# Will this change to a Trainium2 kernel pass its check?

The kernel runs 3 model parts in a row (bertl, mixerl, mpt1b) on the 8 cores of one Trainium2 chip. It is written with Tile and Bass and kept as a source tree under src/, which a build step joins into one file. The check builds it, runs it in the instruction-level simulator with the race detector on, and compares the outputs with a reference. The source before the change passes.

## The change

~~~diff
--- a/src/bertl/attention.py
+++ b/src/bertl/attention.py
@@ -29,7 +29,7 @@
         pt = self.k.arena.sb(f"pt{odd}", [P, TT, BLOCK], BF16)
         self.heads[head] = MixHead(self.k, pt, self.values.v, head, self.mix, odd)
         return weight_units(self.k, self.bufs, pair, odd, pt, banks)
-    def run(self):
+    def run(self, begin):
         k, arena = self.k, self.k.arena
         self.mix = arena.sb("mix", [P, TT, HEADS * 64], BF16)
         three = Banks(arena, [0, 2, 4])
@@ -46,17 +46,18 @@
         two = Banks(arena, [4, 6])
         units = self._weights(1, two)
         emit(*units[:2])
-        second.place(0, 2)
-        second.place(1, 3)
+        second.place(0, 0)
+        second.place(1, 1)
         weave(units[2:], self.heads[0].units())
         weave(self._weights(2, two), self.heads[1].units())
+        begin()
         units = self._weights(3, two)
         emit(*units[:2])
         mixT = arena.sb("mixT", [P, PAIRS, CORES, RUN], BF16)
-        transpose_mix(k, self.mix, mixT, 0, 2)
+        transpose_mix(k, self.mix, mixT, 0, 1)
         weave(units[2:], self.heads[2].units())
         emit(*self.heads[3].units())
-        transpose_mix(k, self.mix, mixT, 1, 3)
+        transpose_mix(k, self.mix, mixT, 1, 0)
         self.own = arena.sb("mixA", [P, CORES, PAIRS, RUN], BF16)
         releases = [mixerl_tokens.receive_channels(k), *ffn.receive(k)]
         k.exchange.opened.wait(k.nc.gpsimd)
--- a/src/bertl/layer.py
+++ b/src/bertl/layer.py
@@ -13,14 +13,16 @@
     k.consts.scale_columns("bq", PAIRS, SCALE)
     attention.projections()
     mpt1b_norm.prepare(k)
-    attention.run()
-    parts = proj.begin(k)
-    k.consts.make_table(1, 3)
-    k.rows.spread(("gm0", "bm0", "gt", "bt"), Banks(k.arena, (0, 1, 2)))
-    hT, rest = proj.run(k, attention, parts)
+    kept = proj.Part(k, "kept", (2, 3), (0, 1))
+    attention.run(kept.begin)
+    k.consts.make_table(1, 4)
+    k.warm.run(13, 5)
+    hT, rest = proj.run(k, attention, kept)
     ffn = Ffn(k, hT)
     ffn.up_kept(0)
     ffn.share_rest(rest)
+    k.rows.spread(("gm0", "bm0", "gt", "bt"), Banks(k.arena, (0, 1)))
+    k.warm.run(6, 1)
     ffn.up_kept(1)
     mixerl_tokens.load(k)
     k.stream.issue(6)
--- a/src/bertl/plan.py
+++ b/src/bertl/plan.py
@@ -26,8 +26,8 @@
     Buf("hid_rest", 2 * UNIT_TILES * REST * 2, "b.up", "b.rest"),
     Buf("back_rest", KT * REST * 2, "b.up", "m.up"),
     *(Buf(f"{n}_rest", KT * REST * 2, "b.late", "m.up") for n in ("forth", "zT")),
-    *(Buf(n, D * 2, "b.proj", "m.up") for n in ("gm0", "bm0")),
-    Buf("packed_rows", 5 * D * 2, "b.load", "b.proj"),
+    *(Buf(n, D * 2, "b.up", "m.up") for n in ("gm0", "bm0")),
+    Buf("packed_rows", 5 * D * 2, "b.load", "b.up"),
     Buf("y_kept", D * 2, "b.out", "m.up"),
     Buf("y_rest", D * 2, "m.up", "m.down"),
 ]
--- a/src/bertl/proj.py
+++ b/src/bertl/proj.py
@@ -8,11 +8,11 @@
 class Part:
     def __init__(self, k, name, banks, places):
         self.k, self.name, self.places = k, name, places
-        self.rows = {"kept": KEPT, "rest": REST}[name]
+        self.rows, self.banks = {"kept": KEPT, "rest": REST}[name], banks
         self.stats = RowStats(k, self.rows, 2)
-        self.ps = [k.arena.ps(b, [P, CHUNK], F32, "o") for b in banks]
     def begin(self):
         k, rows, x = self.k, self.rows, self.k.take(f"x_{self.name}")
+        self.ps = [k.arena.ps(b, [P, CHUNK], F32, "o") for b in self.banks]
         for ps, cols in zip(self.ps, HALVES):
             k.nc.tensor.matmul(ps[:rows], lhsT=k.consts.ones[0:1, :rows], rhs=k.rows.single("bo", cols), start=True, stop=False)
             k.nc.tensor.matmul(ps[:rows], lhsT=k.consts.ident[:rows, :rows], rhs=x[:rows, cols], start=False, stop=False)
@@ -28,17 +28,13 @@
         self.stats.normalize_act(self.n[: self.rows, HALVES[1]], self.ps[1][: self.rows])
     def to_features(self, out):
         to_features(self.k, out, self.n, self.rows, self.places, "ga", "ba")
-def begin(k):
-    parts = [Part(k, "kept", (4, 5), (0, 1)), Part(k, "rest", (6, 7), (2, 3))]
-    for part in parts:
-        part.begin()
-    return parts
-def run(k, attention, parts):
+def run(k, attention, kept):
     w = [k.stream.take("wo0.0"), k.stream.take("wo0.1")]
-    kept, rest = parts
+    rest = Part(k, "rest", (6, 7), (4, 5))
     mix_kept, mix_rest = attention.spread()
     kept.project(mix_kept, w)
     kept.normalize()
+    rest.begin()
     rest.project(mix_rest, w)
     hT = k.arena.sb("hT_kept", [P, KT, KEPT], BF16)
     kept.to_features(hT)
--- a/src/common/rows.py
+++ b/src/common/rows.py
@@ -15,7 +15,6 @@
             for h in range(2):
                 cols, ps = slice(h * CHUNK, (h + 1) * CHUNK), banks.tile([P, CHUNK], F32, "row")
                 nc.tensor.matmul(ps[:], lhsT=self.k.consts.ones[0:1, :], rhs=self.packed[:, i, cols], start=True, stop=True)
-                self.k.warm.run(1, 3)
                 if h:
                     nc.scalar.copy(out=tile[:, cols], in_=ps[:])
                 else:
--- a/src/mixerl/channels.py
+++ b/src/mixerl/channels.py
@@ -30,6 +30,7 @@
     w = [k.stream.take(f"cup{u}.{a}") for u in range(2) for a in range(2)]
     shared.up(0, w, "cup", banks[:4])
     fillers[0]()
+    k.warm.run(8, 2)
     shared.up(1, w, "cup", banks)
     fillers[1]()
     k.stream.free(4)
--- a/src/mixerl/plan.py
+++ b/src/mixerl/plan.py
@@ -4,7 +4,7 @@
 from src.common.stream import Load
 from src.common.tokens import KEPT, KEPT_PIECES, rows_of_all
 BUFS = [
-    *(Buf(n, D * 2, "b.proj", "m.norm") for n in ("gt", "bt")),
+    *(Buf(n, D * 2, "b.up", "m.norm") for n in ("gt", "bt")),
     Buf("btd", 2, "b.up", "m.join"),
     Buf("wtd", 4 * 768 * 2, "b.up", "b.down"),
     Buf("wtd_own", 4 * 768 * 2, "b.down", "m.tokens"),
~~~

## Review

The diff moves the begin call of the kept projection into Attention.run in src/bertl/attention.py and changes bank numbers of place and transpose_mix. This read asks which PSUM banks are in use by each step around that hunk, and in which order they are issued.

~~~text
$ cat -n src/bertl/attention.py | sed -n '1,80p'
1	from src.bertl import ffn
2	from src.bertl.config import HEADS, PAIRS, TT
3	from src.bertl.mix import MixHead, transpose_mix
4	from src.bertl.qkv import Values, project_qk, qk_buffers, transpose_x
5	from src.bertl.scores import Maxima, weight_units
6	from src.common.arena import Banks
7	from src.common.dims import BF16, CORES, KT, P
8	from src.common.order import emit, weave
9	from src.common.tokens import BLOCK, KEPT, REST, RUN
10	from src.mixerl import tokens as mixerl_tokens
11	class Attention:
12	    def __init__(self, k):
13	        self.k, self.bufs, self.values = k, qk_buffers(k), Values(k)
14	        self.single, self.heads = Banks(k.arena, [6, 7]), {}
15	    def transposes(self):
16	        self.xT = transpose_x(self.k, self.k.take("xs"), Banks(self.k.arena, [2, 3, 4, 5]))
17	    def projections(self):
18	        take = self.k.stream.take
19	        self.w = {"k": take("wk"), "q": take("wq"), "v": take("wv")}
20	        for name in "kq":
21	            for i in range(2):
22	                self._project(name, 0, i, True)
23	    def _project(self, name, pair, i, both=False):
24	        project_qk(self.k, self.xT, self.w[name], self.bufs, pair, name, i, self.single, both)
25	    def _values(self, *tiles):
26	        return [lambda t=t: self.values.tile(self.xT, self.w["v"], t, self.single) for t in tiles]
27	    def _weights(self, head, banks):
28	        pair, odd = divmod(head, 2)
29	        pt = self.k.arena.sb(f"pt{odd}", [P, TT, BLOCK], BF16)
30	        self.heads[head] = MixHead(self.k, pt, self.values.v, head, self.mix, odd)
31	        return weight_units(self.k, self.bufs, pair, odd, pt, banks)
32	    def run(self):
33	        k, arena = self.k, self.k.arena
34	        self.mix = arena.sb("mix", [P, TT, HEADS * 64], BF16)
35	        three = Banks(arena, [0, 2, 4])
36	        first, second = (Maxima(k, self.bufs, pair, three) for pair in range(PAIRS))
37	        fillers = [lambda name=name, i=i: self._project(name, 1, i) for name in "kq" for i in range(2)]
38	        weave([lambda t=t: first.tile(t) for t in range(TT)], fillers + self._values(0, 1))
39	        first.negate()
40	        second.tile(0)
41	        emit(*self._values(2), lambda: first.place(0, 0), lambda: first.place(1, 1), *self._values(3, 4))
42	        weave(self._weights(0, Banks(arena, [6])), [lambda t=t: second.tile(t) for t in range(1, TT)])
43	        k.stream.free(3)
44	        k.exchange.open()
45	        second.negate()
46	        two = Banks(arena, [4, 6])
47	        units = self._weights(1, two)
48	        emit(*units[:2])
49	        second.place(0, 2)
50	        second.place(1, 3)
51	        weave(units[2:], self.heads[0].units())
52	        weave(self._weights(2, two), self.heads[1].units())
53	        units = self._weights(3, two)
54	        emit(*units[:2])
55	        mixT = arena.sb("mixT", [P, PAIRS, CORES, RUN], BF16)
56	        transpose_mix(k, self.mix, mixT, 0, 2)
57	        weave(units[2:], self.heads[2].units())
58	        emit(*self.heads[3].units())
59	        transpose_mix(k, self.mix, mixT, 1, 3)
60	        self.own = arena.sb("mixA", [P, CORES, PAIRS, RUN], BF16)
61	        releases = [mixerl_tokens.receive_channels(k), *ffn.receive(k)]
62	        k.exchange.opened.wait(k.nc.gpsimd)
63	        self.arrival = k.exchange.all_to_all((self.own, self.own[:]), (mixT, mixT[:]), "R p k S c -> S p R k c", releases)
64	    def spread(self):
65	        nc, arena = self.k.nc, self.k.arena
66	        kept, rest = arena.sb("mixK", [P, KT, KEPT], BF16), arena.sb("mixR", [P, KT, REST], BF16)
67	        at = self.own[:].rearrange("p (b g) k c -> p b (g k) c", b=2)
68	        self.arrival.wait(nc.vector, nc.scalar)
69	        nc.vector.tensor_copy(out=kept[:, :, :RUN], in_=at[:, 0])
70	        nc.vector.tensor_copy(out=kept[:, :, RUN:], in_=at[:, 1, :, : KEPT - RUN])
71	        nc.scalar.copy(out=rest[:], in_=at[:, 1, :, KEPT - RUN :])
72	        return kept, rest
~~~

Lines 46 to 59 showed bank numbers 4 and 6 for the weights, 2 and 3 for the old second.place and transpose_mix; the banks of MixHead are not shown there. From the import on line 3, this read asks which PSUM banks MixHead takes through its last argument odd, and how transpose_mix uses its last argument.

~~~text
$ cat -n src/bertl/mix.py | sed -n '1,50p'
1	from src.bertl.config import HD, HEADS, HV, TT
2	from src.common.dims import ALU, BF16, CORES, F32, P
3	from src.common.linear import accumulate
4	from src.common.tokens import RUN_PIECES
5	class MixHead:
6	    def __init__(self, k, pt, v, head, mix, bank):
7	        self.k, self.pt, self.v, self.head, self.mix, self.bank = k, pt, v, head, mix, bank
8	        self.ps = None
9	    def tile(self, t):
10	        if t == 0:
11	            self.ps = self.k.arena.ps(self.bank, [P, TT, HV], F32, "av")
12	        accumulate(self.k, self.ps[:, t, :], [(self.pt[:, j, t * P : (t + 1) * P], self.v[:, j, self.head, :]) for j in range(TT)])
13	        if t == TT - 1:
14	            self._divide()
15	    def _divide(self):
16	        nc, ps = self.k.nc, self.ps
17	        inv = self.k.scratch.tile([P, TT, 1], F32, name="inv_sum")
18	        nc.vector.reciprocal(out=inv[:], in_=ps[:, :, HD:HV])
19	        out = self.mix[:, :, self.head * HD : (self.head + 1) * HD]
20	        nc.vector.tensor_tensor(out=out, in0=ps[:, :, :HD], in1=inv[:].to_broadcast([P, TT, HD]), op=ALU.mult)
21	    def units(self):
22	        return [lambda t=t: self.tile(t) for t in range(TT)]
23	def transpose_mix(k, mix, mixT, pair, bank):
24	    ps = k.arena.ps(bank, [P, TT * P], BF16, "mt")
25	    for t in range(TT):
26	        k.nc.tensor.transpose(ps[:, t * P : (t + 1) * P], mix[:, t, pair * P : (pair + 1) * P], k.consts.ident[:])
27	    b = k.consts.column("bv", pair)
28	    for first, n, base in RUN_PIECES:
29	        src = ps[:, base : base + CORES * n].rearrange("p (s i) -> p s i", i=n)
30	        k.nc.vector.tensor_scalar_add(mixT[:, pair, :, first : first + n], src, b)
~~~

Lines 46 to 59 of src/bertl/attention.py did not show what a bank slot holds or how wide the score tiles are. From the import of weight_units and Maxima on line 5, this read asks how wide the tiles of weight_units and of place are, and which banks they cover.

~~~text
$ cat -n src/bertl/scores.py | sed -n '1,70p'
1	from concourse import mybir
2	from src.bertl.config import HALF, HD, TT
3	from src.common.dims import ACT, ALU, BF16, F32, P
4	def head_views(bufs, pair, odd):
5	    q, kk = bufs["qo" if odd else "qe", pair], bufs["ko" if odd else "ke", pair]
6	    own = slice(HD, P) if odd else slice(0, HD)
7	    wide = slice(0, P) if odd else slice(0, HD + 1)
8	    extra = slice(0, 1) if odd else slice(HD, HD + 1)
9	    return q, kk, own, wide, extra
10	class Maxima:
11	    def __init__(self, k, bufs, pair, banks):
12	        self.k, self.bufs, self.pair, self.banks = k, bufs, pair, banks
13	        self.top = k.scratch.tile([P, 2, TT], F32, name="row_max")
14	    def tile(self, t):
15	        nc = self.k.nc
16	        ps = [self.banks.tile([P, 2, 512], F32, "s") for _ in range(2)]
17	        for i in range(2):
18	            for odd in (0, 1):
19	                q, kk, own, _, _ = head_views(self.bufs, self.pair, odd)
20	                cols = slice(i * HALF, (i + 1) * HALF)
21	                nc.tensor.matmul(ps[odd][:, i, :HALF], lhsT=q[own, t * P : (t + 1) * P], rhs=kk[own, cols], start=True, stop=True)
22	        for odd in (0, 1):
23	            nc.vector.tensor_reduce(out=self.top[:, odd, t : t + 1], in_=ps[odd][:, :, :HALF], axis=mybir.AxisListType.XY, op=ALU.max)
24	    def negate(self):
25	        self.neg = self.k.scratch.tile([P, 2, TT], BF16, name="row_neg")
26	        self.k.nc.vector.tensor_scalar_mul(self.neg[:], self.top[:], -1.0)
27	    def place(self, odd, bank):
28	        k = self.k
29	        q, _, _, _, extra = head_views(self.bufs, self.pair, odd)
30	        ps = k.arena.ps(bank, [P, TT * P], BF16, "m")
31	        for t in range(TT):
32	            k.nc.tensor.transpose(ps[extra, t * P : (t + 1) * P], self.neg[:, odd, t : t + 1], k.consts.ident[:])
33	        k.nc.vector.tensor_copy(out=q[extra, :], in_=ps[extra, :])
34	def weight_units(k, bufs, pair, odd, out, banks):
35	    nc = k.nc
36	    q, kk, _, wide, _ = head_views(bufs, pair, odd)
37	    def unit(t):
38	        ps = banks.tile([P, 2, 512], F32, "st")
39	        for i in range(2):
40	            cols = slice(i * HALF, (i + 1) * HALF)
41	            nc.tensor.matmul(ps[:, i, :HALF], lhsT=kk[wide, t * P : (t + 1) * P], rhs=q[wide, cols], start=True, stop=True)
42	        nc.scalar.activation(out=out[:, t, :].rearrange("p (i n) -> p i n", i=2), in_=ps[:, :, :HALF], func=ACT.Exp)
43	    return [lambda t=t: unit(t) for t in range(TT)]
~~~

The hunk in src/bertl/attention.py alters bank numbers but did not show how a PSUM bank is reserved. From the import of Banks on line 6, this read asks how arena.ps and arena.sb place a tile.

~~~text
$ cat -n src/common/arena.py | sed -n '1,80p'
1	from contextlib import contextmanager
2	from dataclasses import dataclass
3	import concourse.bass as bass
4	from src.common.dims import BANK, P
5	ALIGN = 64
6	SBUF_BYTES = 192 * 1024
7	@dataclass(frozen=True)
8	class Buf:
9	    name: str
10	    bytes: int
11	    first: str
12	    last: str
13	def pack(bufs, stages, limit=SBUF_BYTES):
14	    order = {s: i for i, s in enumerate(stages)}
15	    placed, offsets = [], {}
16	    for b in sorted(bufs, key=lambda b: (-(order[b.last] - order[b.first]), -b.bytes)):
17	        lo, hi = order[b.first], order[b.last]
18	        assert lo <= hi, b
19	        size = -(-b.bytes // ALIGN) * ALIGN
20	        taken = sorted((o, o + n) for o, n, f, l in placed if f <= hi and lo <= l)
21	        at = 0
22	        for start, end in taken:
23	            if at + size <= start:
24	                break
25	            at = max(at, end)
26	        assert at + size <= limit, f"SBUF plan is full: {b} at {at}; {report(placed, stages)}"
27	        assert b.name not in offsets, b.name
28	        placed.append((at, size, lo, hi))
29	        offsets[b.name] = at
30	    return offsets
31	def report(placed, stages):
32	    return {s: sum(n for _, n, f, l in placed if f <= i <= l) for i, s in enumerate(stages)}
33	class Arena:
34	    def __init__(self, sbuf, psum, bufs, stages):
35	        self.sbuf, self.psum = sbuf, psum
36	        self.sizes = {b.name: b.bytes for b in bufs}
37	        self.offsets = pack(bufs, stages)
38	        self.top = max(self.offsets[n] + self.sizes[n] for n in self.sizes)
39	    def sb(self, name, shape, dtype, part=0):
40	        size = 1
41	        for n in shape[1:]:
42	            size *= n
43	        size *= 4 if "32" in str(dtype) else 2
44	        assert part + size <= self.sizes[name], (name, part + size, self.sizes[name])
45	        return self.sbuf.tile(list(shape), dtype, offset=self.offsets[name] + part, name=name)
46	    def ps(self, bank, shape, dtype, name="ps"):
47	        return self.psum.tile(list(shape), dtype, offset=bank * BANK, name=f"{name}{bank}")
48	class Banks:
49	    def __init__(self, arena, banks, step=1):
50	        self.arena, self.banks, self.step, self.at = arena, banks, step, 0
51	    def tile(self, shape, dtype, name="ps"):
52	        bank = self.banks[self.at % len(self.banks)]
53	        self.at += 1
54	        return self.arena.ps(bank, shape, dtype, name)
55	@contextmanager
56	def open_arena(tc, bufs, stages):
57	    with tc.tile_pool(name="arena", bufs=1) as sbuf:
58	        with tc.tile_pool(name="banks", bufs=1, space=bass.MemoryType.PSUM) as psum:
59	            yield Arena(sbuf, psum, bufs, stages)
~~~

Lines 13 to 47 of src/common/arena.py showed that pack places the buffers by their stage ranges and sizes, and that a PSUM tile's offset comes from its bank; mix.py line 11 puts MixHead on bank 0 or 1. The hunk in src/bertl/plan.py changes some of those stage ranges. This read asks which ranges x_kept, mix, mixT, pt0, packed_rows and the b.up buffers have.

~~~text
$ cat -n src/bertl/plan.py | sed -n '1,60p'
1	from src.bertl.config import HEADS, HV, TT, UNIT_TILES
2	from src.common.arena import Buf
3	from src.common.dims import D, KT
4	from src.common.loads import deep_chunks, interleaved, wide_chunks
5	from src.common.tokens import BLOCK, KEPT, REST
6	BUFS = [
7	    *(Buf(f"xs{t}", D * 2, "b.load", "b.load") for t in range(TT)),
8	    Buf("xT", KT * BLOCK * 2, "b.load", "b.attn"),
9	    *(Buf(f"{n}{i}", BLOCK * 2, "b.load", "b.attn") for n in ("qe", "qo", "ke", "ko") for i in range(2)),
10	    Buf("v", TT * HEADS * HV * 2, "b.load", "b.attn"),
11	    *(Buf(f"pt{i}", TT * BLOCK * 2, "b.attn", "b.attn") for i in range(2)),
12	    Buf("mix", TT * 256 * 2, "b.qkv", "b.attn"),
13	    Buf("mixT", 2 * BLOCK * 2, "b.attn", "b.proj"),
14	    Buf("mixA", 2 * BLOCK * 2, "b.load", "b.proj"),
15	    Buf("mixK", KT * KEPT * 2, "b.proj", "b.proj"),
16	    Buf("mixR", KT * REST * 2, "b.proj", "b.proj"),
17	    Buf("x_kept", D * 2, "b.load", "b.proj"),
18	    Buf("x_rest", D * 2, "b.load", "b.proj"),
19	        Buf("n_kept", D * 2, "b.proj", "b.proj"),
20	    Buf("n_rest", D * 2, "b.proj", "b.up"),
21	    *(Buf(f"{n}_kept", KT * KEPT * 2, "b.proj", "b.down") for n in ("hT", "back")),
22	    Buf("other_kept", KT * KEPT * 2, "b.attn", "b.down"),
23	    *(Buf(f"hid_kept{i}", UNIT_TILES * KEPT * 2, "b.proj", "b.down") for i in range(2)),
24	    *(Buf(f"{n}_kept", KT * KEPT * 2, "b.down", "b.down") for n in ("forth", "zT")),
25	    Buf("both_rest", 2 * KT * REST * 2, "b.attn", "b.rest"),
26	    Buf("hid_rest", 2 * UNIT_TILES * REST * 2, "b.up", "b.rest"),
27	    Buf("back_rest", KT * REST * 2, "b.up", "m.up"),
28	    *(Buf(f"{n}_rest", KT * REST * 2, "b.late", "m.up") for n in ("forth", "zT")),
29	    *(Buf(n, D * 2, "b.proj", "m.up") for n in ("gm0", "bm0")),
30	    Buf("packed_rows", 5 * D * 2, "b.load", "b.proj"),
31	    Buf("y_kept", D * 2, "b.out", "m.up"),
32	    Buf("y_rest", D * 2, "m.up", "m.down"),
33	]
34	def loads(k):
35	    ins = k.ins
36	    first = [interleaved(f"w{n}", ins[f"bertl_w_{n}"]) for n in ("k", "q", "v")]
37	    return first + wide_chunks("wo", ins["bertl_w_o"]) + wide_chunks("wup", ins["bertl_w_up"]) + deep_chunks("wdown", ins["bertl_w_down"])
~~~

Plan lines 17, 18 and 30 showed x_kept, x_rest and packed_rows live from b.load to b.proj, so their ranges cover a begin inside attention. The diff moves begin in src/bertl/proj.py, whose Part holds statistics tiles. This read asks what project, normalize, to_features and run use, in what order.

~~~text
$ cat -n src/bertl/proj.py | sed -n '1,60p'
1	from src.bertl.config import EPS
2	from src.common.dims import BF16, CHUNK, D, F32, KT, P
3	from src.common.loads import ROWS
4	from src.common.norm import RowStats
5	from src.common.tokens import KEPT, REST
6	from src.common.transpose import to_features
7	HALVES = [slice(h * CHUNK, (h + 1) * CHUNK) for h in range(2)]
8	class Part:
9	    def __init__(self, k, name, banks, places):
10	        self.k, self.name, self.places = k, name, places
11	        self.rows = {"kept": KEPT, "rest": REST}[name]
12	        self.stats = RowStats(k, self.rows, 2)
13	        self.ps = [k.arena.ps(b, [P, CHUNK], F32, "o") for b in banks]
14	    def begin(self):
15	        k, rows, x = self.k, self.rows, self.k.take(f"x_{self.name}")
16	        for ps, cols in zip(self.ps, HALVES):
17	            k.nc.tensor.matmul(ps[:rows], lhsT=k.consts.ones[0:1, :rows], rhs=k.rows.single("bo", cols), start=True, stop=False)
18	            k.nc.tensor.matmul(ps[:rows], lhsT=k.consts.ident[:rows, :rows], rhs=x[:rows, cols], start=False, stop=False)
19	    def project(self, mix, w):
20	        for ps, cols in zip(self.ps, HALVES):
21	            for kt in range(KT):
22	                self.k.nc.tensor.matmul(ps[: self.rows], lhsT=mix[:, kt, : self.rows], rhs=w[kt // ROWS][:, kt % ROWS, cols], start=False, stop=kt == KT - 1)
23	            self.stats.add(ps[: self.rows])
24	    def normalize(self):
25	        self.stats.finish(EPS, shift=True)
26	        self.n = self.k.arena.sb(f"n_{self.name}", [P, D], BF16)
27	        self.stats.normalize(self.n[: self.rows, HALVES[0]], self.ps[0][: self.rows])
28	        self.stats.normalize_act(self.n[: self.rows, HALVES[1]], self.ps[1][: self.rows])
29	    def to_features(self, out):
30	        to_features(self.k, out, self.n, self.rows, self.places, "ga", "ba")
31	def begin(k):
32	    parts = [Part(k, "kept", (4, 5), (0, 1)), Part(k, "rest", (6, 7), (2, 3))]
33	    for part in parts:
34	        part.begin()
35	    return parts
36	def run(k, attention, parts):
37	    w = [k.stream.take("wo0.0"), k.stream.take("wo0.1")]
38	    kept, rest = parts
39	    mix_kept, mix_rest = attention.spread()
40	    kept.project(mix_kept, w)
41	    kept.normalize()
42	    rest.project(mix_rest, w)
43	    hT = k.arena.sb("hT_kept", [P, KT, KEPT], BF16)
44	    kept.to_features(hT)
45	    rest.normalize()
46	    k.stream.free(2)
47	    return hT, rest
~~~

Lines 19 to 30 of src/bertl/proj.py showed project and normalize reading the banks that begin filled, and to_features using places. The layer hunk puts rows.spread on banks 0 and 1 and warm.run on bank 1 between share_rest and up_kept. This read asks which banks up_kept and share_rest of Ffn hold and what they receive.

~~~text
$ cat -n src/bertl/ffn.py | sed -n '1,60p'
1	from src.bertl.config import UNIT_TILES
2	from src.common.dims import BF16, KT, P
3	from src.common.mlp import Joint, Shared
4	from src.common.tokens import KEPT, REST
5	def receive(k):
6	    tiles = [k.arena.sb("other_kept", [P, KT, KEPT], BF16), k.arena.sb("both_rest", [P, 2, KT, REST], BF16)]
7	    k.put(other_kept=tiles[0], both_rest=tiles[1])
8	    return tiles
9	class Ffn:
10	    def __init__(self, k, hT):
11	        self.k, self.banks = k, (2, 3, 4, 5, 6, 7)
12	        self.w_up = [k.stream.take(f"wup{u}.{a}") for u in range(2) for a in range(2)]
13	        self.kept = Shared(k, "kept", hT, k.take("other_kept"), UNIT_TILES)
14	        self.kept.swap()
15	    def up_kept(self, which):
16	        self.kept.up(which, self.w_up, "bup", self.banks)
17	    def share_rest(self, rest):
18	        self.rest = Joint(self.k, "rest", self.k.take("both_rest"), UNIT_TILES)
19	        rest.to_features(self.rest.both[:, 0])
20	        self.rest.swap()
21	    def down_kept(self):
22	        self.w_down = [self.k.stream.take(f"wdown{j}") for j in range(4)]
23	        self.kept.down_other(self.w_down, self.banks)
24	    def total_kept(self):
25	        self.kept.down_own(self.w_down, self.banks, "bdown", (0, 1), self.kept.hT)
26	        return self.kept.add_back()
27	    def up_rest(self):
28	        self.rest.up(self.w_up, "bup", self.banks)
29	        self.k.stream.free(4)
30	        self.rest.down_open((6, 7))
31	    def down_rest(self, tiles):
32	        self.rest.down(tiles, self.w_down, "bdown", (2, 3, 4, 5))
33	    def send_rest(self):
34	        self.rest.send_back()
35	        self.k.stream.free(4)
~~~

Ffn line 11 gave banks 2 to 7, line 19 runs rest.to_features after up_kept(0), now on banks 4 and 5 by the hunk in proj.py; those lines did not show whether up leaves accumulators open. From the import on line 3, this read asks which banks Shared.up holds after it returns.

~~~text
$ cat -n src/common/mlp.py | sed -n '1,75p'
1	from src.common.dims import ACT, BF16, F32, P
2	from src.common.linear import accumulate
3	from src.common.loads import ROWS
4	from src.common.pipeline import Job
5	from src.common.transpose import TokenSum
6	TILES = 8
7	def weight(chunks, kt, m):
8	    return chunks[kt // ROWS][:, kt % ROWS, m * P : (m + 1) * P]
9	def turns(m):
10	    return ("dve", "act")[m % 2]
11	class Mlp:
12	    def __init__(self, k, name, tokens):
13	        self.k, self.name, self.tokens = k, name, tokens
14	        self.back = k.arena.sb(f"back_{name}", [P, TILES, tokens], BF16)
15	    def _places(self, banks, shape):
16	        return [self.k.arena.ps(b, [P, *shape], F32, "mlp") for b in banks]
17	    def _up(self, up, moving, hid, bias, banks, shape, reads):
18	        k = self.k
19	        def job(m):
20	            chunks, cols = up[2 * (m // TILES) : 2 * (m // TILES) + 2], m % TILES
21	            pairs = [(weight(chunks, kt, cols), moving(kt)) for kt in range(2 * ROWS)]
22	            gelu = dict(out=hid[:, m], func=ACT.Gelu_apprx_tanh, bias=k.consts.column(bias, m))
23	            return Job(lambda ps: accumulate(k, ps[:], pairs), lambda ps: k.nc.scalar.activation(in_=ps[:], **gelu))
24	        k.pipeline.run([job(m) for m in range(hid.shape[1])], self._places(banks, shape), [*up, *reads], [hid, k.consts.table_of(bias)])
25	    def _copy(self, engine, out, ps):
26	        if engine == "act":
27	            return self.k.nc.scalar.copy(out=out, in_=ps)
28	        return self.k.nc.vector.tensor_copy(out=out, in_=ps)
29	    def _add_bias(self, engine, out, ps, b):
30	        if engine == "act":
31	            return self.k.nc.scalar.activation(out=out, in_=ps, func=ACT.Identity, bias=b)
32	        return self.k.nc.vector.tensor_scalar_add(out, ps, b)
33	    def add_back(self):
34	        self.arrival.wait(self.k.nc.tensor)
35	        for m in range(TILES):
36	            self.total.add(self.back, m, last=m % (TILES // 2) == TILES // 2 - 1)
37	        return self.total
38	class Shared(Mlp):
39	    def __init__(self, k, name, hT, other, units, act_only=False):
40	        super().__init__(k, name, hT.shape[2])
41	        self.hT, self.other, self.act_only = hT, other, act_only
42	        self.hid = [k.arena.sb(f"hid_{name}{i}", [P, units, self.tokens], BF16) for i in range(2)]
43	    def swap(self):
44	        self.arrival = self.k.pair.swap((self.other, self.other[:]), (self.hT, self.hT[:]), [self.back])
45	    def up(self, which, chunks, bias, banks):
46	        if which:
47	            self.arrival.wait(self.k.nc.tensor)
48	        src = (self.hT, self.other)[which]
49	        self._up(chunks, lambda kt: src[:, kt, :], self.hid[which], bias, banks, [self.tokens], [src])
50	    def _engine(self, m):
51	        return "act" if self.act_only else turns(m)
52	    def down_other(self, chunks, banks):
53	        k = self.k
54	        part = k.arena.sb(f"forth_{self.name}", [P, TILES, self.tokens], BF16)
55	        def job(m):
56	            e, pairs = self._engine(m), [(weight(chunks, kt, m), self.hid[1][:, kt, :]) for kt in range(self.hid[1].shape[1])]
57	            return Job(lambda ps: accumulate(k, ps[:], pairs), lambda ps: self._copy(e, part[:, m, :], ps[:]), e)
58	        k.pipeline.run([job(m) for m in range(TILES)], self._places(banks, [self.tokens]), [*chunks, self.hid[1]], [part])
59	        self.arrival = k.pair.swap((self.back, self.back[:]), (part, part[:]))
60	    def down_own(self, chunks, banks, bias, sum_banks, residual=None):
61	        k, hid, extra = self.k, self.hid[0], [residual] if residual is not None else []
62	        out = k.arena.sb(f"zT_{self.name}", [P, TILES, self.tokens], BF16)
63	        total = self.total = TokenSum(k, self.tokens, sum_banks)
64	        def job(m):
65	            e, b = self._engine(m), k.consts.column(bias, m)
66	            pairs = [(k.consts.ident[:], r[:, m, :]) for r in extra]
67	            pairs += [(weight(chunks, kt, m), hid[:, kt, :]) for kt in range(hid.shape[1])]
68	            drain = lambda ps: self._add_bias(e, out[:, m, :], ps[:], b)
69	            return Job(lambda ps: accumulate(k, ps[:], pairs), drain, e, lambda: total.add(out, m))
70	        reads, writes = [*chunks, hid, *extra, k.consts.ident], [out, k.consts.table_of(bias)]
71	        k.pipeline.run([job(m) for m in range(TILES)], self._places(banks, [self.tokens]), reads, writes, total.ps)
72	class Joint(Mlp):
73	    def __init__(self, k, name, both, units):
74	        super().__init__(k, name, both.shape[3])
75	        self.both = both
~~~

Line 24 of src/common/mlp.py showed up draining each job to hid within pipeline.run; the close of its places was not shown. From the layer hunk, where warm.run, Part and Banks move, this grep asks who else takes a PSUM bank and which lines keep scratch tiles.

~~~text
$ grep -rnE 'warm\b|Warm|scratch =|tile_pool|Banks\(|arena\.ps\(|def (make_table|single|take|spread|scale_columns)|RowStats\(|fillers|packed' src
src/mpt1b/norm.py:33:    ps = k.arena.ps(2, [P, KT, KEPT], BF16, "n3")
src/mpt1b/layer.py:9:    k.warm.run(12, 3)
src/mpt1b/layer.py:12:    banks = Banks(k.arena, (4, 5, 6, 7, 2, 3))
src/mpt1b/layer.py:24:            k.warm.run(8, 4)
src/mpt1b/mlp.py:49:    ps = k.arena.ps(bank, [P, 2, SLICE], F32, "sum")
src/bertl/proj.py:12:        self.stats = RowStats(k, self.rows, 2)
src/bertl/proj.py:13:        self.ps = [k.arena.ps(b, [P, CHUNK], F32, "o") for b in banks]
src/bertl/mix.py:11:            self.ps = self.k.arena.ps(self.bank, [P, TT, HV], F32, "av")
src/bertl/mix.py:24:    ps = k.arena.ps(bank, [P, TT * P], BF16, "mt")
src/bertl/layer.py:19:    k.rows.spread(("gm0", "bm0", "gt", "bt"), Banks(k.arena, (0, 1, 2)))
src/bertl/plan.py:30:    Buf("packed_rows", 5 * D * 2, "b.load", "b.proj"),
src/bertl/attention.py:14:        self.single, self.heads = Banks(k.arena, [6, 7]), {}
src/bertl/attention.py:16:        self.xT = transpose_x(self.k, self.k.take("xs"), Banks(self.k.arena, [2, 3, 4, 5]))
src/bertl/attention.py:35:        three = Banks(arena, [0, 2, 4])
src/bertl/attention.py:37:        fillers = [lambda name=name, i=i: self._project(name, 1, i) for name in "kq" for i in range(2)]
src/bertl/attention.py:38:        weave([lambda t=t: first.tile(t) for t in range(TT)], fillers + self._values(0, 1))
src/bertl/attention.py:42:        weave(self._weights(0, Banks(arena, [6])), [lambda t=t: second.tile(t) for t in range(1, TT)])
src/bertl/attention.py:46:        two = Banks(arena, [4, 6])
src/bertl/attention.py:64:    def spread(self):
src/bertl/scores.py:30:        ps = k.arena.ps(bank, [P, TT * P], BF16, "m")
src/bertl/out.py:8:    stats = RowStats(k, count, 2)
src/schedule.py:18:from src.common.warm import Warm
src/schedule.py:38:    with open_arena(tc, bufs, STAGES) as arena, tc.tile_pool(name="scratch", bufs=4) as scratch, tc.manual_schedule(engines=ENGINES):
src/schedule.py:39:        k.arena, k.scratch = arena, scratch
src/schedule.py:41:        k.sends, k.exchange, k.pair, k.warm = Sends(k), Exchange(k), Pair(k), Warm(k)
src/schedule.py:66:    k.warm.run(4, 1)
src/common/transpose.py:8:    ps = [k.arena.ps(b, [P, KT // 2, rows], BF16, "tr") for b in banks]
src/common/transpose.py:20:        self.ps = [k.arena.ps(b, [P, CHUNK], F32, "sum") for b in banks]
src/common/warm.py:2:class Warm:
src/common/warm.py:8:        ps = self.k.arena.ps(bank, [P, CHUNK], F32, "warm")
src/common/arena.py:54:        return self.arena.ps(bank, shape, dtype, name)
src/common/arena.py:57:    with tc.tile_pool(name="arena", bufs=1) as sbuf:
src/common/arena.py:58:        with tc.tile_pool(name="banks", bufs=1, space=bass.MemoryType.PSUM) as psum:
src/common/stream.py:37:    def take(self, name):
src/common/mlp.py:16:        return [self.k.arena.ps(b, [P, *shape], F32, "mlp") for b in banks]
src/common/rows.py:6:        self.packed = self.k.arena.sb("packed_rows", [1, len(self.sources), 1024], BF16)
src/common/rows.py:7:        return self.packed, [(self.packed[:, i, :], self.k.ins[s][:].unsqueeze(0)) for i, s in enumerate(self.sources.values())]
src/common/rows.py:8:    def single(self, name, cols):
src/common/rows.py:9:        return self.packed[:, list(self.sources).index(name), cols]
src/common/rows.py:10:    def spread(self, names, banks):
(59 lines in all)
~~~

The grep showed PSUM takers in attention, proj, transpose, mlp and warm.py line 8, and a scratch pool of 4 buffers at schedule.py line 38; it cut 19 lines, among them the channels fillers. From the channels hunk, warm.run(8, 2) follows fillers[0]. This read asks which bank tiles up holds across it.

~~~text
$ cat -n src/mixerl/channels.py | sed -n '1,60p'
1	from src.common.dims import ALU, BF16, CHUNK, D, F32, KT, P
2	from src.common.mlp import Shared
3	from src.common.norm import RowStats
4	from src.common.tokens import KEPT
5	from src.common.transpose import to_features
6	from src.mixerl.tokens import EPS
7	def join(k, y, arrival):
8	    nc = k.nc
9	    x2 = k.arena.sb("x2", [KEPT, D], F32)
10	    stats = RowStats(k, KEPT, 2)
11	    arrival.wait(nc.vector, nc.tensor)
12	    k.warm.run(18, 1)
13	    t, bias = arrival.tile[:].rearrange("p r c -> p (r c)"), k.take("btd")
14	    for half in range(2):
15	        cols = slice(half * CHUNK, (half + 1) * CHUNK)
16	        add = nc.vector.scalar_tensor_tensor(out=x2[:, cols], in0=t[:, cols], scalar=bias[:], in1=y[:KEPT, cols], op0=ALU.add, op1=ALU.add)
17	        stats.add(x2[:, cols])
18	    stats.finish(EPS, shift=True)
19	    n = k.arena.sb("n2", [KEPT, D], BF16)
20	    stats.normalize(n[:, :CHUNK], x2[:, :CHUNK])
21	    stats.normalize_act(n[:, CHUNK:], x2[:, CHUNK:])
22	    hT = k.arena.sb("h2T", [P, KT, KEPT], BF16)
23	    to_features(k, hT, n, KEPT, (0, 1), "gc", "bc")
24	    shared = Shared(k, "mixer", hT, k.take("h2_other"), 16, act_only=True)
25	    shared.swap()
26	    return x2, shared, add
27	def mlp(k, x2, shared, fillers):
28	    nc = k.nc
29	    banks = (2, 3, 4, 5, 6, 7)
30	    w = [k.stream.take(f"cup{u}.{a}") for u in range(2) for a in range(2)]
31	    shared.up(0, w, "cup", banks[:4])
32	    fillers[0]()
33	    shared.up(1, w, "cup", banks)
34	    fillers[1]()
35	    k.stream.free(4)
36	    w = [k.stream.take(f"cdown{j}") for j in range(4)]
37	    shared.down_other(w, banks)
38	    shared.down_own(w, banks, "cdown", (0, 1))
39	    total = shared.add_back()
40	    k.warm.run(9, 2)
41	    k.stream.free(4)
42	    y1 = k.arena.sb("y1", [KEPT, D], BF16)
43	    stats = RowStats(k, KEPT, 2)
44	    for h in range(2):
45	        cols = slice(h * CHUNK, (h + 1) * CHUNK)
46	        nc.vector.tensor_tensor(out=y1[:, cols], in0=x2[:, cols], in1=total.half(h), op=ALU.add)
47	        stats.add(y1[:, cols])
48	    return y1, stats
~~~

Line 33 of channels.py answered in part: up(1) takes banks 2 to 7 after fillers[0] anyway, so warm on bank 2 adds no new overwrite. From the plan hunks, open remain the SBUF sum in b.up and the RowStats scratch ring. This grep asks which other buffers cross b.up, the constants, and the scratch tile names.

~~~text
$ grep -rnE 'Buf\(.*, "b\.(load|qkv|attn|proj|up)", ("[^b]|[A-Z])|Buf\(.*(STAGES|first|last|name)|scratch\.tile\(|^STAGES|^(KEPT|REST|BLOCK|RUN|UNIT_TILES|TT|KT|D|P|HV|HD|HEADS|CORES|SLOTS?|SLOT_BYTES|BANK|HALF)\b.*=|^[A-Z]+, .* = [0-9]' src
src/mpt1b/plan.py:10:    Buf("pick", TOKENS * 2, "b.load", "t.down"),
src/main.py:3:HEADS = ("core_b", "hbm")
src/bertl/mix.py:17:        inv = self.k.scratch.tile([P, TT, 1], F32, name="inv_sum")
src/bertl/config.py:5:HEADS = 4
src/bertl/config.py:7:HD = 64
src/bertl/config.py:8:HV = HD + 1
src/bertl/config.py:9:TT = BLOCK // P
src/bertl/config.py:10:HALF = BLOCK // 2
src/bertl/config.py:11:UNIT_TILES = 2048 // P
src/bertl/plan.py:27:    Buf("back_rest", KT * REST * 2, "b.up", "m.up"),
src/bertl/plan.py:29:    *(Buf(n, D * 2, "b.proj", "m.up") for n in ("gm0", "bm0")),
src/bertl/scores.py:13:        self.top = k.scratch.tile([P, 2, TT], F32, name="row_max")
src/bertl/scores.py:25:        self.neg = self.k.scratch.tile([P, 2, TT], BF16, name="row_neg")
src/schedule.py:25:SLOTS, LATE_SLOTS = 14, 4
src/schedule.py:30:    bufs = [Buf(f"ring{i}", CHUNK_BYTES, first, last) for i in range(SLOTS)]
src/schedule.py:31:    bufs += [Buf(f"ring{SLOTS + i}", CHUNK_BYTES, LATE_FROM, last) for i in range(LATE_SLOTS)]
src/schedule.py:32:    bufs += [Buf("ident", 256, first, last), Buf("ones", 256, first, last), Buf("zeros", 1024, first, last), Buf("opening", 64, first, last), Buf("col_rows", 512, first, "b.proj"), Buf("minus_half", 4, first, last)]
src/schedule.py:33:    bufs += [Buf("col_table0", 512, first, last), Buf("col_table1", 512, first, last)]
src/common/stages.py:1:STAGES = (
src/common/tokens.py:2:BLOCK = 640
src/common/tokens.py:3:RUN = 80
src/common/tokens.py:5:KEPT = 96
src/common/tokens.py:6:REST = OWN - KEPT
src/common/norm.py:6:        self.raw = k.scratch.tile([rows, pieces, k.nc.vector.BN_STATS_DIM], F32, name=f"{tag}_raw")
src/common/norm.py:7:        self.both = k.scratch.tile([rows, k.nc.vector.BN_AGGR_DIM], F32, name=f"{tag}_aggr")
src/common/norm.py:8:        self.rstd = k.scratch.tile([rows, 1], F32, name=f"{tag}_rstd")
src/common/norm.py:9:        self.shift = k.scratch.tile([rows, 1], F32, name=f"{tag}_shift")
src/common/dims.py:6:CORES = 8
src/common/dims.py:8:P = 128
src/common/dims.py:9:D = 1024
src/common/dims.py:10:KT = D // P
src/common/dims.py:11:BANK = 2048
src/mixerl/plan.py:7:    *(Buf(n, D * 2, "b.proj", "m.norm") for n in ("gt", "bt")),
src/mixerl/plan.py:8:    Buf("btd", 2, "b.up", "m.join"),
src/mixerl/plan.py:12:    Buf("h0A", D * 2, "b.attn", "m.tokens"),
~~~

The grep showed ring buffers at schedule.py lines 30 and 31, the second group from LATE_FROM, and constants BLOCK 640, KEPT 96, D 1024; norm.py lines 6 to 9 name scratch apart from inv_sum. Since the plan hunk adds packed_rows to b.up, this grep asks for LATE_FROM, CHUNK_BYTES, OWN, the remaining buffers of that stage, and x_kept's load.

~~~text
$ grep -rnE 'LATE_FROM|CHUNK_BYTES =|^ROWS|^(OWN|TOKENS)\b|x_\{|x_kept|"b\.[a-z]+", "b\.[a-z]+", "b\.|Buf\("(wtd|btd|pick|h[0-9]|x[0-9]|[acdegijklqrstuvwz][a-z0-9_]*)"|Buf\(.*"b\.[a-z]+", "[^b]|^CHUNK |^CHUNK\b|first, last =|first =' src
src/mpt1b/plan.py:5:TOKENS = CORES * ODDS
src/mpt1b/plan.py:10:    Buf("pick", TOKENS * 2, "b.load", "t.down"),
src/mpt1b/plan.py:16:    Buf("thid", KT * TOKENS * 2, "t.up", "t.down"),
src/bertl/proj.py:15:        k, rows, x = self.k, self.rows, self.k.take(f"x_{self.name}")
src/bertl/proj.py:39:    mix_kept, mix_rest = attention.spread()
src/bertl/proj.py:40:    kept.project(mix_kept, w)
src/bertl/load_x.py:15:    for name, rows, places in (("x_kept", KEPT, KEPT_PIECES), ("x_rest", REST, REST_PIECES)):
src/bertl/plan.py:10:    Buf("v", TT * HEADS * HV * 2, "b.load", "b.attn"),
src/bertl/plan.py:17:    Buf("x_kept", D * 2, "b.load", "b.proj"),
src/bertl/plan.py:27:    Buf("back_rest", KT * REST * 2, "b.up", "m.up"),
src/bertl/plan.py:28:    *(Buf(f"{n}_rest", KT * REST * 2, "b.late", "m.up") for n in ("forth", "zT")),
src/bertl/plan.py:29:    *(Buf(n, D * 2, "b.proj", "m.up") for n in ("gm0", "bm0")),
src/bertl/plan.py:31:    Buf("y_kept", D * 2, "b.out", "m.up"),
src/bertl/plan.py:36:    first = [interleaved(f"w{n}", ins[f"bertl_w_{n}"]) for n in ("k", "q", "v")]
src/schedule.py:26:LATE_FROM = "b.out"
src/schedule.py:27:ROWS = {"bo": "bertl_b_o", "gm0": "bertl_g_m", "bm0": "bertl_b_m", "gt": "mixerl_g_t0", "bt": "mixerl_b_t0"}
src/schedule.py:29:    first, last = STAGES[0], STAGES[-1]
src/schedule.py:31:    bufs += [Buf(f"ring{SLOTS + i}", CHUNK_BYTES, LATE_FROM, last) for i in range(LATE_SLOTS)]
src/schedule.py:32:    bufs += [Buf("ident", 256, first, last), Buf("ones", 256, first, last), Buf("zeros", 1024, first, last), Buf("opening", 64, first, last), Buf("col_rows", 512, first, "b.proj"), Buf("minus_half", 4, first, last)]
src/schedule.py:33:    bufs += [Buf("col_table0", 512, first, last), Buf("col_table1", 512, first, last)]
src/common/tokens.py:4:OWN = 2 * RUN
src/common/dims.py:13:CHUNK = 512
src/common/dims.py:14:CHUNK_BYTES = 8192
src/common/loads.py:3:ROWS = 4
src/mixerl/layer.py:6:    x2, shared, first = channels.join(k, y, arrival)
src/mixerl/plan.py:7:    *(Buf(n, D * 2, "b.proj", "m.norm") for n in ("gt", "bt")),
src/mixerl/plan.py:8:    Buf("btd", 2, "b.up", "m.join"),
src/mixerl/plan.py:9:    Buf("wtd", 4 * 768 * 2, "b.up", "b.down"),
src/mixerl/plan.py:10:    Buf("wtd_own", 4 * 768 * 2, "b.down", "m.tokens"),
src/mixerl/plan.py:11:    Buf("h0", D * 2, "m.norm", "m.tokens"),
src/mixerl/plan.py:12:    Buf("h0A", D * 2, "b.attn", "m.tokens"),
src/mixerl/plan.py:14:    Buf("t_out", D * 2, "m.tokens", "m.join"),
src/mixerl/plan.py:15:    Buf("t_in", D * 2, "m.norm", "m.join"),
src/mixerl/plan.py:16:    Buf("x2", D * 4, "m.join", "m.down"),
~~~

The grep gave LATE_FROM as b.out, CHUNK_BYTES 8192 and OWN 2*RUN, so b.up carries 14 rings, 114688 bytes; the extra packed_rows there is 5*1024*2 = 10240. The x_kept load showed only as a name in load_x.py line 15; when it is issued stays open. Does the changed kernel pass the build, race detector and comparison?

## Verdict

1. The change fills the kept projection's banks 2 and 3 inside attention, creates its statistics early, and delays rest.begin and rows.spread. 2. Before, kept used 4 and 5 after attention, while second.place and transpose_mix used 2 and 3. 3. Now weight tiles, two banks wide (scores.py 38), cover 4 to 7; MixHead takes 0 or 1 (attention.py 30). transpose_mix 0 on bank 1 follows heads[1] and precedes heads[3]; transpose_mix 1 on bank 0 follows heads[2]. The place calls precede heads[0] and heads[1]. Banks 2 and 3 stay free for kept. 4. rest.to_features on 4 and 5 lies between two up calls on 2 to 7, as the old 2 and 3 did; pipeline.run's release was not read. The warm tile on bank 2 is followed by up(1) on the same bank (channels.py 33). 5. Statistics scratch (norm.py 6 to 9) has names apart from row_max, row_neg and inv_sum, with 4 buffers; the default tag was not read. 6. Risk that weighs most: packed_rows in b.up. The late rings begin at b.out, so in b.up the 14 early rings take 114688 bytes and packed_rows 10240 more, of 196608. x_kept and packed_rows span b.load to the begin. 7. Open: when x_kept's load is issued, and mixT's release after the exchange before gm0 may reuse its bytes; both likely harmless.

Forecast: passes.

## The check

~~~text
tile_stack_bertl_mixerl_mpt1b.py: 43 modules, 1492 lines
Relative error of output 0 in the simulator: 4.709e-03
Relative error of output 1 in the simulator: 5.954e-03
Relative error of output 2 in the simulator: 6.782e-03
1 passed
~~~

## What the pass rests on

The check passed, with output errors 4.709e-03, 5.954e-03 and 6.782e-03. The safety likely rests on transpose_mix avoiding banks 2 and 3 while the kept projection holds them; what Tile does with a tile placed over a live one was not read. This grep asks where tile.py handles offsets, overlaps and releases.

~~~text
$ grep -rnE 'offset|overlap|release|waiting for tile slot' lib/concourse/tile.py
(library or docs, not printed)
~~~

The grep on tile.py showed no rule for overlapping tiles. This grep turns to docs and asks what happens when a tile at a fixed offset lands on the bytes of an older one that still has later accesses.

~~~text
$ grep -rnE 'explicit offset|offset=|overlapping tile|tile release|released (when|after|at)|waiting for tile slot|at a fixed|use.after.release|last (use|access|reader)' docs
(library or docs, not printed)
~~~

The grep pointed to docs/trainium-docs/programming-models/02-tile.md lines 48 to 65: tiles with offsets may overlap, and the first write of a tile waits for earlier tiles there. It was cut before saying which accesses count. This read asks what happens to later reads of a tile whose bytes were taken over.

~~~text
$ cat -n docs/trainium-docs/programming-models/02-tile.md | sed -n '44,66p'
(library or docs, not printed)
~~~

Line 48 of the Tile page states, for tiles placed with offset=, that the first write of a tile is held back until the last use of the tiles written before it on its bytes; such a wait may be part of a cycle. Does the return of the second transpose_mix to bank 3 close such a cycle?

The second transpose_mix on bank 0 keeps bank 3 for the kept accumulator that begin opened inside attention. Its last use is normalize_act in Part.normalize, after project, which reads mixK from the exchange of mixT. With transpose_mix back on bank 3, its first transpose waits for that last use, while that use needs mixT, which the transpose feeds. The build should find this cycle and refuse the kernel.

~~~diff
--- a/src/bertl/attention.py
+++ b/src/bertl/attention.py
@@ -57,7 +57,7 @@
         transpose_mix(k, self.mix, mixT, 0, 1)
         weave(units[2:], self.heads[2].units())
         emit(*self.heads[3].units())
-        transpose_mix(k, self.mix, mixT, 1, 0)
+        transpose_mix(k, self.mix, mixT, 1, 3)
         self.own = arena.sb("mixA", [P, CORES, PAIRS, RUN], BF16)
         releases = [mixerl_tokens.receive_channels(k), *ffn.receive(k)]
         k.exchange.opened.wait(k.nc.gpsimd)
~~~

Likely a deadlock at the build: Tile's scheduler should report a core waiting for a tile slot, with tile mt3 of transpose_mix waiting on tile o3 of the kept projection, before any simulation.

~~~text
tile_stack_bertl_mixerl_mpt1b.py: 43 modules, 1492 lines
E   concourse.bass_interp.DeadlockException: Deadlock detected!
E   Tile mt3_819 (needed by I-820, InstMatmult from src/bertl/mix.py:26) is waiting for a slot of tag 'offset=6144 bytes=2048 bufs=1 align_bytes=32' of pool 'banks' (bufs=1); all of that tag's slots are held by o3_725.
E   If the tiles on a line above must be live at the same time, raise bufs= for their tag or give some of them another tag.
E   If tiles on the same bytes must be live at the same time, give one of them other bytes, for example with offset= or a larger ring window.
Core 0 deadlocked waiting for tile slot mt3_819 (space=PSUM, bytes=262144, tag=Some("offset=6144 bytes=2048 bufs=1 align_bytes=32_banks_98")) in I-820
(cores stuck: [0]; every core's waits and its program are in check.log)
1 failed
~~~

## Why

In src/bertl/attention.py, kept.begin now writes the projection's PSUM tiles o2 and o3 before both transpose_mix calls, which moved from banks 2 and 3 to 1 and 0. The changed kernel passed. Putting only the second transpose_mix back on bank 3 made the build stop with a deadlock: mt3, needed by the transpose at src/bertl/mix.py:26, waited for the slot held by o3. That tile is still needed by project and normalize, which follow the exchange of mixT that this transpose feeds. The runs do not isolate the first transpose_mix, the place calls, the buffer ranges or the warm calls. In these runs the second transpose_mix built on a bank without an accumulator awaiting later use, and deadlocked on the bank of one whose remaining use depended on it.

Read before the verdict: src/bertl/attention.py:1-80, src/bertl/mix.py:1-50, src/bertl/scores.py:1-70, src/common/arena.py:1-80, src/bertl/plan.py:1-60, src/bertl/proj.py:1-60, src/bertl/ffn.py:1-60, src/common/mlp.py:1-75, src/mixerl/channels.py:1-60.
